# Will this change to a Trainium2 kernel pass its check?

The kernel runs 3 model parts in a row (pe, gru, lumina) on the 8 cores of one Trainium2 chip. It is written with Tile and Bass and kept as a source tree under src/, which a build step joins into one file. The check builds it, runs it in the instruction-level simulator with the race detector on, and compares the outputs with a reference. The source before the change passes.

## The change

~~~diff
--- a/src/gru/section.py
+++ b/src/gru/section.py
@@ -10,7 +10,7 @@
 BIASES = ((), (), (), (0, 1), (2, 3), (4,))
 def section(tc, a, t, k, ins, stream, tk):
     nc = tc.nc
-    s = Sems(tc, "g", own="ho yg yl yu lw fs dw fin", pe="pb pr pz pn pl pu dn fm bt yr", act="r z n da rl rp yc", dve="dv h t1 t2 zh on hb hm fy y st fi fo hr rs lf")
+    s = Sems(tc, "g", own="ho yg pl yu fs dw fin", pe="pb pr pz pn pu dn fm bt yr", act="r z n da rl rp yc", dve="dv h t1 t2 zh on hb hm fy y st fi fo hr rs lf lw yl")
     done = {}
     a.used.clear()
     with tc.tile_critical(name="gru", done=done):
@@ -71,11 +71,14 @@
         s.dn.up(mlp.spread_e(nc, a, t, stream, tk))
         s.dn.wait(nc.scalar, len(FREES) + 1)
         mlp.store_scale(nc, a, t, s)
+        s.fs.wait(nc.sync, 1)
+        for part in (1, 2):
+            tk["lw_o"] += l_load.w_o(nc, t, ins, stream, part)
         fold.second_half(nc, t, s, stream, tk, range(3, 6))
         s.bt.wait(nc.vector, 1)
         s.fs.up(fold.store(nc, a, t))
         mlp.finish_e(nc, a, t, s)
-        early = [(s.yg, ["y_g"]), (s.ho, ["hn_own"]), (s.yl, [0]), (s.yu, ["gyl", 1]), (s.lw, ["lwqkv"]), (s.fs, ["lbias", "lbv", "lwraw"]), (s.dw, ["w_down", "lw_oa"])]
+        early = [(s.yg, ["y_g"]), (s.ho, ["hn_own"]), (s.yu, ["gyl", 0, 1]), (s.fs, ["lwqkv", "lbias", "lbv", "lwraw"]), (s.dw, ["w_down"])]
         close(nc, a, s, done, "dve act pe pool", early)
 def loads(nc, t, s, ins, stream, tk):
     sp = nc.sync
--- a/src/lumina/load.py
+++ b/src/lumina/load.py
@@ -22,13 +22,14 @@
     k["lg"] += [stream.load(sp, t["lgp"][:, 64 * j : 64 * j + 64], ins[f"lumina_g_{x}n"][:].partition_broadcast(1)) for j, x in enumerate("qk")]
     k["lcs"] = [x for j, name in enumerate(("lumina_cos", "lumina_sin")) for x in rope.load(stream, sp, ins[name], t["lcs"], j, ((0, 2),))]
     return k
-def mlp_down(nc, t, ins, stream):
+def mlp_down(nc, t, ins, stream, half):
     w = ins["lumina_w_down"].rearrange("(r p m) n -> p r (m n)", r=8, m=4)
     out = t["lw_down"][:, :, :].rearrange("p (r m) n -> p r (m n)", r=8)
-    return {"lw_down": [stream.load(nc.sync, out[:, 4 * i : 4 * i + 4, :], w[:, 4 * i : 4 * i + 4, :]) for i in range(2)]}
+    four = slice(4 * half, 4 * half + 4)
+    return stream.load(nc.sync, out[:, four, :], w[:, four, :])
 def own_mod5(nc, t, every, pid):
     flat = every.rearrange("r o f -> (r o f)")[5 * c.D : 6 * c.D].unsqueeze(0)
-    nc.sync.dma_start(out=t["lm5row"][:, :], in_=flat[:, bass.ds(pid * 192, 192)])
+    nc.sync.dma_start(out=t["lm5row"][:, :], in_=flat[:, bass.ds(pid % 4 * 384, 384)])
 def gate_up(nc, t, ins, stream, i):
     name, m = ("gate", "up")[i % 2], i // 2
     w = ins["lumina_w_" + name].rearrange("(p c) n -> p c n", c=c.K)
@@ -36,8 +37,8 @@
 def w_o(nc, t, ins, stream, part):
     w = ins["lumina_w_o"].rearrange("(s d) n -> d s n", d=192)
     if part < 2:
-        return [stream.load(nc.sync, t["lw_oa"][:, i, :], w[0:128, i, :], max_dma_last_dim=SHORT) for i in range(4 * part, 4 * part + 4)]
-    return [stream.load((nc.sync, nc.gpsimd)[odd], t["lw_ob"][64 * odd : 64 * odd + 64, :, :], w[128:192, odd::2, :]) for odd in range(2)]
+        return [stream.load(nc.sync, t[f"lw_o{part}"][:, i, :], w[0:128, 4 * part + i, :], max_dma_last_dim=SHORT) for i in range(4)]
+    return [stream.load((nc.sync, nc.scalar)[odd], t["lw_ob"][64 * odd : 64 * odd + 64, :, :], w[128:192, odd::2, :]) for odd in range(2)]
 def rows(nc, t, every, stream):
     flat = every.rearrange("r o f -> (r o f)")[2 * c.D : 5 * c.D]
     return {"mod_rows": [stream.load(nc.sync, t["lmods"][:, 0:3, :], flat.rearrange("(j g f) -> g j f", j=3, g=4))]}
--- a/src/lumina/mlp.py
+++ b/src/lumina/mlp.py
@@ -3,15 +3,16 @@
 from src.lumina import config as c
 AF = mybir.ActivationFunctionType
 ALU = mybir.AluOpType
-PIECES = range(8)
+CHUNKS, STEPS = range(4), range(8)
+OUT, HALF = 384, 192
 def wires(tc):
     left = tc.alloc_semaphore("hid_left")
-    return [Wire(tc, f"hid{j}", left) for j in PIECES]
+    return [Wire(tc, f"hid{m}", left) for m in CHUNKS]
 def hidden(nc, a, t, s, stream, tk, k):
     if k == 0:
         for ticket in tk["lw_gu"]:
             stream.need(nc.tensor, ticket)
-    u, m = k // 4, k % 4
+    m, u = k // 2, k % 2
     s.sg.wait(nc.tensor, k - 1)
     s.hd.wait(nc.tensor, k - 1)
     for i, name in enumerate(("lw_gate", "lw_up")):
@@ -19,32 +20,34 @@
         for ch in range(c.K):
             last = nc.tensor.matmul(out, lhsT=t[name][:, ch, m::4], rhs=t["lh2_all"][:, :, ch, 16 * u : 16 * u + 16], start=ch == 0, stop=ch == c.K - 1)
         s.pg.up(last)
-def gate(t, k):
-    return t["lsg"][:, k % 4, 128 * (k // 4) : 128 * (k // 4) + 128]
 def silu(nc, a, t, s, k):
     s.pg.wait(nc.scalar, 2 * k + 1)
-    s.sg.up(nc.scalar.activation(gate(t, k), a.bank(2 * (k % 2), 128), AF.Silu))
+    s.sg.up(nc.scalar.activation(t["lsg"][:, k, :], a.bank(2 * (k % 2), 128), AF.Silu))
 def multiply(nc, a, t, s, k):
+    m, u = k // 2, k % 2
     s.sg.wait(nc.vector, k + 1)
     s.pg.wait(nc.vector, 2 * k + 2)
-    s.hd.up(nc.vector.tensor_tensor(out=t["lhid"][:, k, :], in0=a.bank(2 * (k % 2) + 1, 128), in1=gate(t, k), op=ALU.mult))
-def send(nc, t, s, wire, k):
-    s.hd.wait(nc.gpsimd, k + 1)
-    wire.put(nc, t["lhid_all"][:, k, :, :], t["lhid"][:, k, :], repeat="R p f -> S p R f")
-def down(nc, a, t, s, stream, tk, wire, k):
+    four = lambda x: x.unsqueeze(1).broadcast_to([128, 4, 128])
+    s.hd.up(nc.vector.tensor_tensor(out=t["lhid"][:, m, 4 * u : 4 * u + 4, :], in0=four(a.bank(2 * (k % 2) + 1, 128)), in1=four(t["lsg"][:, k, :]), op=ALU.mult))
+def send(nc, t, s, wire, m):
+    s.hd.wait(nc.gpsimd, 2 * m + 2)
+    wire.put(nc, t["lhid_all"][:, m, :, :], t["lhid"][:, m, :, :], rearrange="R p S f -> S p R f")
+def down(nc, a, t, s, stream, tk, wire, m):
     for ticket in tk["lw_down"]:
         stream.need(nc.tensor, ticket)
     wire.need(nc.tensor)
-    m = k % 4
-    for r in range(8):
-        last = nc.tensor.matmul(a.bank(4 + k // 4, 192), lhsT=t["lhid_all"][:, k, r, :], rhs=t["lw_down"][:, 4 * r + m, :], start=m + r == 0, stop=m + r == 10)
-    if m == 3:
-        s.pd.up(last)
-def finish(nc, a, t, s, u, x):
+    parts = ((0, OUT),) if m < 3 else ((0, HALF), (HALF, HALF))
+    for at, w in parts:
+        for r in range(8):
+            last = nc.tensor.matmul(a.bank(4, w, at=at), lhsT=t["lhid_all"][:, m, r, :], rhs=t["lw_down"][:, 4 * r + m, at : at + w], start=m + r == 0, stop=m + r == 10, skip_group_check=True)
+        if m == 3:
+            s.pd.up(last)
+def finish(nc, a, t, s, x):
     v = nc.vector
-    s.pd.wait(v, s.pd.count())
-    if u == 0:
-        x.need(v)
-    s.yt.wait(v, s.yt.up(v.tensor_tensor(out=t["lyt"][:, :], in0=a.bank(4 + u, 192), in1=t["lm5"][:, :], op=ALU.mult)))
-    s.y.up(v.tensor_tensor(out=t[f"ly{u}"][:, :], in0=t["lx_all"][:, u, :], in1=t["lyt"][:, :], op=ALU.add))
+    x.need(v)
+    for h in range(2):
+        cols = slice(HALF * h, HALF * h + HALF)
+        s.pd.wait(v, h + 1)
+        s.yt.wait(v, s.yt.up(v.tensor_tensor(out=t["lyt"][:, cols], in0=a.bank(4, HALF, at=HALF * h), in1=t["lm5"][:, cols], op=ALU.mult)))
+        s.y.up(v.tensor_tensor(out=t["ly"][:, cols], in0=t["lx_all"][:, cols], in1=t["lyt"][:, cols], op=ALU.add))
 
--- a/src/lumina/mod.py
+++ b/src/lumina/mod.py
@@ -54,7 +54,7 @@
     s.mr.up(nc.scalar.copy(t[f"mod{2 + i}"][:, :], a.bank(5 + i, c.W)))
 def spread_own(nc, a, t, s):
     s.m1.wait(nc.tensor, 1)
-    s.mp.up(nc.tensor.matmul(a.bank(6, 192), lhsT=t["lone"][:, :], rhs=t["lm5row"][:, :], start=True, stop=True))
+    s.mp.up(nc.tensor.matmul(a.bank(6, c.W), lhsT=t["lone"][:, :], rhs=t["lm5row"][:, :], start=True, stop=True))
     s.mp.wait(nc.scalar, s.mp.count())
-    s.mr.up(nc.scalar.copy(t["lm5"][:, :], a.bank(6, 192)))
+    s.mr.up(nc.scalar.copy(t["lm5"][:, :], a.bank(6, c.W)))
 
--- a/src/lumina/out.py
+++ b/src/lumina/out.py
@@ -1,11 +1,11 @@
 from src.common.first import to_first
-from src.lumina import config as c
-HALF, COLS = c.D // 2, c.D // 8
-def send(tc, t, u, body):
-    out = t[f"lout{u}"]
-    to_first(tc, [(lambda rank: out[:, COLS * rank : COLS * rank + COLS], t[f"ly{u}"][:, :])], [out[:, :]], f"y2_{u}", body)
-def store(nc, t, out, u, here):
+from src.lumina.mlp import OUT
+def send(tc, t, body):
+    outs = t["lout0"], t["lout1"]
+    place = lambda rank: outs[rank // 4][:, OUT * (rank % 4) : OUT * (rank % 4) + OUT]
+    to_first(tc, [(place, t["ly"][:, :])], [x[:, :] for x in outs], "y2", body)
+def store(nc, t, out, here):
     rows = out.rearrange("(n p) d -> p n d", n=2)
-    nc.sync.dma_start(out=rows[:, u, 0:HALF], in_=t[f"lout{u}"][:, 0:HALF], cond=here[0])
-    nc.scalar.dma_start(out=rows[:, u, HALF:], in_=t[f"lout{u}"][:, HALF:], cond=here[1])
+    for u, queue in enumerate((nc.sync, nc.scalar)):
+        queue.dma_start(out=rows[:, u, :], in_=t[f"lout{u}"][:, :], cond=here[u])
 
--- a/src/lumina/plan.py
+++ b/src/lumina/plan.py
@@ -26,16 +26,21 @@
     "lwqkv": ("D", 31744, (128, 6, 576), BF),
 }
 PLAN = {
-    "lw_oa": ("A", 0, (128, 8, 1536), BF),
-    "lw_ob": ("A", 24576, (128, 4, 1536), BF),
+    "lw_o0": ("A", 0, (128, 4, 1536), BF),
+    "lw_o1": ("B", 27648, (128, 4, 1536), BF),
+    "lw_ob": ("B", 39936, (128, 4, 1536), BF),
     "lw_gate": ("B", 0, (128, 12, 512), BF),
     "lw_up": ("B", 12288, (128, 12, 512), BF),
-    "lw_down": ("A", 36864, (128, 32, 192), BF),
-    "lxs": ("A", 49152, (32, 8, 192), F32),
-    "lout1": ("A", 55296, (128, 1536), BF),
+    "lw_down": ("A", 36864, (128, 32, 384), BF),
+    "lout1": ("A", 61440, (128, 1536), BF),
     "lmods": ("C", 0, (4, 4, 384), F32),
     "lgroup": ("C", 6144, (4, 128), F32),
     "lone": ("C", 6656, (1, 128), F32),
+    "lm5row": ("C", 7168, (1, 384), F32),
+    "lrb": ("C", 8704, (128, 4, 32), BF),
+    "lperm": ("C", 8960, (128, 128), F32),
+    "lxs": ("C", 9472, (128, 384), F32),
+    "lyt": ("C", 11008, (128, 384), F32),
     "mod2": ("D", 4096, (128, 384), F32),
     "mod3": ("D", 5632, (128, 384), F32),
     "mod4": ("D", 7168, (128, 384), F32),
@@ -59,21 +64,17 @@
     "lnmT": ("A", 54432, (128, 256), BF),
     "lrc": ("A", 54944, (128, 3, 256), F32),
     "lsend": ("A", 58016, (128, 8, 2, 32), BF),
-    "lrecv": ("B", 43008, (128, 8, 2, 32), BF),
-    "lrb": ("A", 60064, (128, 4, 32), BF),
-    "lmodh": ("B", 27648, (128, 384), F32),
-    "lh2": ("B", 29184, (128, 384), BF),
-    "lh2_own": ("B", 29952, (128, 12, 32), BF),
-    "lh2_all": ("B", 30720, (128, 8, 12, 32), BF),
-    "lsg": ("B", 36864, (128, 4, 256), F32),
-    "lhid": ("B", 40960, (128, 8, 128), BF),
-    "lhid_all": ("B", 44032, (128, 8, 8, 128), BF),
+    "lrecv": ("B", 52224, (128, 8, 2, 32), BF),
+    "lh2_all": ("A", 12288, (128, 8, 12, 32), BF),
+    "lsg": ("A", 18432, (128, 8, 128), F32),
+    "lhid": ("A", 22528, (128, 4, 8, 128), BF),
+    "lmodh": ("A", 30720, (128, 384), F32),
+    "lh2": ("A", 32256, (128, 384), BF),
+    "lh2_own": ("A", 33024, (128, 12, 32), BF),
+    "lhid_all": ("B", 44032, (128, 4, 8, 128), BF),
     "lout0": ("B", 60416, (128, 1536), BF),
-    "ly0": ("B", 63488, (128, 192), BF),
-    "ly1": ("B", 63872, (128, 192), BF),
-    "lyt": ("B", 64256, (128, 192), F32),
-    "lx_all": ("B", 24576, (128, 2, 192), F32),
-    "lm5": ("B", 26112, (128, 192), F32),
-    "lm5row": ("B", 26880, (1, 192), F32),
+    "ly": ("B", 63488, (128, 384), BF),
+    "lx_all": ("B", 24576, (128, 384), F32),
+    "lm5": ("B", 26112, (128, 384), F32),
 }
 
--- a/src/lumina/proj.py
+++ b/src/lumina/proj.py
@@ -12,7 +12,7 @@
         if i == 8:
             s.rb.wait(nc.tensor, 1)
         left = t["lrecv"][:, i, 0, :] if i < 8 else t["lrb"][:, i - 8, :]
-        w = t["lw_oa"][:, i, :] if i < 8 else t["lw_ob"][:, i - 8, :]
+        w = t[("lw_o0", "lw_o1", "lw_ob")[i // 4]][:, i % 4, :]
         for g in range(4):
             last = nc.tensor.matmul(a.bank(0, c.W, rows=slice(32 * g, 32 * g + 32)), lhsT=left, rhs=w[:, c.W * g : c.W * g + c.W], start=i == 0, stop=i == 11, skip_group_check=True)
     s.pj.up(last)
@@ -24,9 +24,13 @@
     s.xt.wait(v, 1)
     s.xm.up(v.tensor_tensor(out=t["lxm"][:, :], in0=t["gyl"][:, :], in1=t["lt32"][:, :], op=ALU.add))
     s.xm.wait(v, 1)
-def unfold(nc, t, s):
-    s.xm.wait(nc.scalar, 1)
-    s.rp.wait(nc.scalar, 1)
-    for g in range(4):
-        s.xs.up(nc.scalar.copy(t["lxs"][:, 2 * g : 2 * g + 2, :].rearrange("p s f -> p (s f)"), t["lxm"][32 * g : 32 * g + 32, :]))
+def permutation(nc, t, k, s):
+    cut = lambda x, pattern: x.rearrange(pattern, g=4, t=2)
+    s.pr.up(nc.vector.tensor_copy(cut(t["lperm"][:, :], "p (t g i) -> p t g i"), cut(k.ident32[:, :], "p (g t i) -> p t g i")))
+def deal(nc, a, t, s):
+    s.pr.wait(nc.tensor, 1)
+    s.xm.wait(nc.tensor, 1)
+    s.px.up(nc.tensor.matmul(a.bank(7, c.W), lhsT=t["lperm"][:, :], rhs=t["lxm"][:, :], start=True, stop=True))
+    s.px.wait(nc.scalar, 1)
+    s.xs.up(nc.scalar.copy(t["lxs"][:, :], a.bank(7, c.W)))
 
--- a/src/lumina/sections.py
+++ b/src/lumina/sections.py
@@ -9,8 +9,6 @@
     a.used.clear()
     with tc.tile_critical(name="lumina_attention", done=done):
         tk |= load.rows(nc, t, every, stream)
-        for part in (1, 2):
-            tk["lw_o"] += load.w_o(nc, t, ins, stream, part)
         rows.need(nc.tensor)
         for j in range(3):
             qkv.project(nc, a, t, s, j)
@@ -60,15 +58,16 @@
         close(nc, a, s, done, "act pe", [(s.yp, ["gyp"])])
 def project(tc, a, t, k, ins, stream, tk, heads):
     nc = tc.nc
-    s = Sems(tc, "lo", own="ho xs fin", pe="pj fm mp", act="rl rp mr", dve="rb m4 xt xm st fi fo hs hr m1")
+    s = Sems(tc, "lo", own="ho xs fin", pe="pj fm mp px", act="rl rp mr", dve="rb m4 xt xm st fi fo hs hr m1 pr")
     done = {}
     a.used.clear()
     with tc.tile_critical(name="lumina_projection", done=done):
         heads.need(nc.vector, nc.tensor)
         heads.need(nc.sync)
-        tk |= load.mlp_down(nc, t, ins, stream)
+        tk["lw_down"] = [load.mlp_down(nc, t, ins, stream, 0)]
         proj.pair_up(nc, t, s)
         s.m1.up(nc.vector.memset(t["lone"][:, :], 1.0))
+        proj.permutation(nc, t, k, s)
         proj.project(nc, a, t, s, stream, tk)
         proj.add(nc, a, t, s, stream, tk)
         ln.stats(nc, t, s, t["lxm"][:, :])
@@ -77,36 +76,26 @@
         ln.rstd(nc, t, k, s)
         ln.normalize_second(nc, t, s)
         ln.turn(nc, s, t["lh2_own"][:, :, :], t["lh2"][:, :])
-        proj.unfold(nc, t, s)
+        proj.deal(nc, a, t, s)
         mod.spread_own(nc, a, t, s)
-        warm(nc, a, t, 8)
+        warm(nc, a, t, 8, 5)
         close(nc, a, s, done, "dve pe act", [(s.ho, ["lh2_own"]), (s.xs, ["lxs"])])
-def first_tile(tc, a, t, k, stream, tk, rows, pieces, x):
+def last(tc, a, t, k, ins, stream, tk, rows, chunks, x):
     nc = tc.nc
     s = Sems(tc, "lm", own="hd y fin", pe="pg pd", act="sg", dve="yt")
     done = {}
     a.used.clear()
-    with tc.tile_critical(name="lumina_mlp_0", done=done):
-        rows.need(nc.tensor)
-        for i in range(8):
+    with tc.tile_critical(name="lumina_mlp", done=done):
+        rows.need(nc.tensor, nc.sync)
+        tk["lw_down"].append(load.mlp_down(nc, t, ins, stream, 1))
+        for i in mlp.STEPS:
             mlp.hidden(nc, a, t, s, stream, tk, i)
             mlp.silu(nc, a, t, s, i)
             mlp.multiply(nc, a, t, s, i)
-        for j in mlp.PIECES:
-            mlp.send(nc, t, s, pieces[j], j)
-        for j in range(4):
-            mlp.down(nc, a, t, s, stream, tk, pieces[j], j)
-        mlp.finish(nc, a, t, s, 0, x)
-        done[(pieces[0].left, sum(wire.n for wire in pieces))] = []
-        close(nc, a, s, done, "dve act pe", [(s.y, ["ly0"])])
-def second_tile(tc, a, t, k, stream, tk, pieces, x):
-    nc = tc.nc
-    s = Sems(tc, "ln", own="y fin", pe="pd", dve="yt")
-    done = {}
-    a.used.clear()
-    with tc.tile_critical(name="lumina_mlp_1", done=done):
-        for j in range(4, 8):
-            mlp.down(nc, a, t, s, stream, tk, pieces[j], j)
-        mlp.finish(nc, a, t, s, 1, x)
-        close(nc, a, s, done, "dve pe", [(s.y, ["ly1"])])
+        for m in mlp.CHUNKS:
+            mlp.send(nc, t, s, chunks[m], m)
+            mlp.down(nc, a, t, s, stream, tk, chunks[m], m)
+        mlp.finish(nc, a, t, s, x)
+        done[(chunks[0].left, sum(wire.n for wire in chunks))] = []
+        close(nc, a, s, done, "dve act pe", [(s.y, ["ly"])])
 
--- a/src/main.py
+++ b/src/main.py
@@ -1,9 +1,9 @@
 from src.schedule import run
 MESH = ("core_a", "core_b", "hbm")
 def input_shard_spec():
-    cols = {n: (None, MESH) for n in ("pe_w_q", "pe_w_k", "pe_w_v", "lumina_w_mod", "lumina_w_q", "lumina_w_k", "lumina_w_v", "lumina_w_gate", "lumina_w_up", "lumina_w_down")}
+    cols = {n: (None, MESH) for n in ("pe_w_q", "pe_w_k", "pe_w_v", "lumina_w_mod", "lumina_w_q", "lumina_w_k", "lumina_w_v", "lumina_w_gate", "lumina_w_up")}
     vecs = {n: (MESH,) for n in ("pe_b_q", "pe_b_k", "pe_b_v", "lumina_b_mod")}
-    return cols | vecs | {"gru_h0": (MESH, None)}
+    return cols | vecs | {"gru_h0": (MESH, None), "lumina_w_down": (None, MESH[1:])}
 def tile_stack_pe_gru_lumina_kernel(tc, ins, outs):
     run(tc, ins, outs)
 
--- a/src/schedule.py
+++ b/src/schedule.py
@@ -32,7 +32,7 @@
     tc.no_sync_barrier()
     stream = Stream(tc)
     rows, heads, rows2, x = (exchange.Wire(tc, n) for n in ("rows", "heads", "rows2", "x"))
-    pieces = mlp.wires(tc)
+    chunks = mlp.wires(tc)
     def before_mix():
         tk = front.section(tc, a, t, k, ins, stream)
         tc.no_sync_barrier()
@@ -70,14 +70,12 @@
     to_first(tc, gru_out.sends(t, y1), [y1[:, :]], "y1")
     tc.no_sync_barrier()
     sections.project(tc, a, t, k, ins, stream, tk, heads)
-    nc.sync.dma_start(out=outs[1][:, :], in_=y1[:, :], cond=pid == 0, max_dma_last_dim=2048)
     tc.no_sync_barrier()
     rows2.send(tc, (t["lh2_all"][:, :, :, :], t["lh2_own"][:, :, :]), repeat="R p q i -> S p R q i")
-    x.send(tc, *((t["lx_all"][:, u, :], t["lxs"][16 * u : 16 * u + 16, :, :]) for u in range(2)), rearrange="R j S f -> S (R j) f")
+    x.send(tc, (t["lx_all"][:, :], t["lxs"][:, :]), rearrange="R (S i) f -> S (R i) f")
     tc.no_sync_barrier()
-    l_out.send(tc, t, 0, lambda: sections.first_tile(tc, a, t, k, stream, tk, rows2, pieces, x))
+    l_out.send(tc, t, lambda: sections.last(tc, a, t, k, ins, stream, tk, rows2, chunks, x))
     tc.no_sync_barrier()
-    l_out.send(tc, t, 1, lambda: sections.second_tile(tc, a, t, k, stream, tk, pieces, x))
-    for u in range(2):
-        l_out.store(nc, t, outs[2], u, (pid == 0, pid_act == 0))
+    nc.sync.dma_start(out=outs[1][:, :], in_=y1[:, :], cond=pid == 0, max_dma_last_dim=2048)
+    l_out.store(nc, t, outs[2], (pid == 0, pid_act == 0))
 
~~~

## Review

Nothing has been printed yet besides the change itself. The change moves lumina tiles between areas A, B and C, widens w_down, and merges two MLP sections. What order of sections, exchanges and area allocations does src/schedule.py set?

~~~text
$ cat -n src/schedule.py | sed -n '1,80p'
1	from src.common import exchange
2	from src.common.arena import Arena
3	from src.common.consts import Consts
4	from src.common.first import to_first
5	from src.common.sems import Sems
6	from src.common.stream import Stream
7	from src.gru import out as gru_out
8	from src.gru import section as gru_section
9	from src.gru.plan import PLAN as GRU_PLAN
10	from src.lumina import attention_true_max as l_true_max
11	from src.lumina import load as l_load
12	from src.lumina import mlp, mod, sections
13	from src.lumina import out as l_out
14	from src.lumina.plan import EARLY as LUMINA_EARLY
15	from src.lumina.plan import PLAN as LUMINA_PLAN
16	from src.pe import attention_true_max, back, front, load, mlp_section
17	from src.pe import out as pe_out
18	from src.pe.plan import PLAN as PE_PLAN
19	def run(tc, ins, outs):
20	    nc = tc.nc
21	    Sems.start()
22	    a = Arena(nc)
23	    k = Consts(tc, a)
24	    t = a.place(PE_PLAN)
25	    a.place(LUMINA_EARLY)
26	    a.place(GRU_PLAN)
27	    a.place(LUMINA_PLAN)
28	    nc.vector.memset(t["ones"][:, :], 1.0)
29	    nc.vector.memset(t["V"][:, :, 64:128], 1.0)
30	    k.early(nc)
31	    k.sums(nc)
32	    tc.no_sync_barrier()
33	    stream = Stream(tc)
34	    rows, heads, rows2, x = (exchange.Wire(tc, n) for n in ("rows", "heads", "rows2", "x"))
35	    pieces = mlp.wires(tc)
36	    def before_mix():
37	        tk = front.section(tc, a, t, k, ins, stream)
38	        tc.no_sync_barrier()
39	        load.own_rows(nc, t, ins)
40	        pid = nc.sync.partition_id()
41	        tc.no_sync_barrier()
42	        attention_true_max.again(tc, a, t, k)
43	        return tk, (pid, nc.scalar.partition_id(), nc.gpsimd.partition_id())
44	    tk, (pid, pid_act, pid_pool) = exchange.scatter(tc, [(t["recv"][:, :, :], t["send"][:, :, :])], body=before_mix)
45	    back.section(tc, a, t, k, ins, stream, tk)
46	    every = mod.gather(tc, t)
47	    mlp_section.section(tc, a, t, k, ins, stream, tk, every)
48	    tc.no_sync_barrier()
49	    (y0_g, y0_e), y1 = pe_out.buffers(nc), gru_out.buffer(nc)
50	    flag = l_true_max.load_flag(nc, t)
51	    tc.no_sync_barrier()
52	    gru_section.section(tc, a, t, k, ins, stream, tk)
53	    tc.no_sync_barrier()
54	    to_first(tc, pe_out.send_g(t, y0_g), [y0_g[:, :]], "y0_g")
55	    pe_out.store(nc.gpsimd, y0_g, outs[0], pid_pool == 0)
56	    tc.no_sync_barrier()
57	    rows.send(tc, (t["hn_all"][:, :, :, :], t["hn_own"][:, :, :]), repeat="R p q i -> S p R q i")
58	    tc.no_sync_barrier()
59	    to_first(tc, pe_out.send_e(t, y0_e), [y0_e[:, :]], "y0_e")
60	    tc.no_sync_barrier()
61	    sections.attend(tc, a, t, k, ins, stream, tk, every, rows)
62	    pe_out.store(nc.sync, y0_e, outs[0], pid == 0)
63	    l_load.own_mod5(nc, t, every, pid)
64	    l_true_max.again(tc, a, t, k, flag)
65	    tc.no_sync_barrier()
66	    heads.send(tc, (t["lrecv"][:, :, :, :], t["lsend"][:, :, :, :]), rearrange="R p S n i -> S p R n i")
67	    tc.no_sync_barrier()
68	    sections.early_rows(tc, a, t, k, stream, tk)
69	    tc.no_sync_barrier()
70	    to_first(tc, gru_out.sends(t, y1), [y1[:, :]], "y1")
71	    tc.no_sync_barrier()
72	    sections.project(tc, a, t, k, ins, stream, tk, heads)
73	    nc.sync.dma_start(out=outs[1][:, :], in_=y1[:, :], cond=pid == 0, max_dma_last_dim=2048)
74	    tc.no_sync_barrier()
75	    rows2.send(tc, (t["lh2_all"][:, :, :, :], t["lh2_own"][:, :, :]), repeat="R p q i -> S p R q i")
76	    x.send(tc, *((t["lx_all"][:, u, :], t["lxs"][16 * u : 16 * u + 16, :, :]) for u in range(2)), rearrange="R j S f -> S (R j) f")
77	    tc.no_sync_barrier()
78	    l_out.send(tc, t, 0, lambda: sections.first_tile(tc, a, t, k, stream, tk, rows2, pieces, x))
79	    tc.no_sync_barrier()
80	    l_out.send(tc, t, 1, lambda: sections.second_tile(tc, a, t, k, stream, tk, pieces, x))
~~~

schedule.py showed the order gru, y0_g, rows, y0_e, attend, own_mod5, heads, early_rows, y1, project, rows2 and x, then the MLP. Where does the lumina plan put each tile in areas A, B, C and D, and which tiles share bytes with the moved ones?

~~~text
$ cat -n src/lumina/plan.py | sed -n '1,78p'
1	from src.common.arena import BF, F32, I32
2	EARLY = {
3	    "w_mod": ("A", 0, (128, 12, 1152), BF),
4	    "modv": ("D", 14336, (65, 384), F32),
5	    "bmod": ("D", 64512, (65, 384), BF),
6	    "lvrow": ("D", 18688, (12, 128), BF),
7	    "condb": ("D", 18944, (128, 12), BF),
8	    "lwraw": ("C", 0, (128, 3, 12, 192), BF),
9	    "lgrow": ("C", 13824, (3, 128), BF),
10	    "lcs": ("C", 14080, (128, 2, 2, 32), BF),
11	    "lcsdup": ("C", 14336, (128, 2, 2, 128), BF),
12	    "modrow": ("D", 42112, (4, 768), F32),
13	    "cosL": ("C", 15872, (128, 256), BF),
14	    "sinL": ("D", 18944, (128, 256), BF),
15	    "scaleT": ("D", 15392, (128, 12), F32),
16	    "modb": ("D", 15680, (128, 12), BF),
17	    "lbias": ("D", 3904, (128, 16), F32),
18	    "lgv": ("D", 3968, (128, 4), F32),
19	    "lraw": ("D", 4000, (128, 12), F32),
20	    "lmv": ("D", 4064, (128, 4), F32),
21	    "lbv": ("D", 64512, (1, 192), BF),
22	    "lgp": ("D", 64256, (1, 128), BF),
23	    "lgs": ("D", 3008, (1, 4), BF),
24	    "lsb": ("D", 2944, (128, 4), F32),
25	    "lflag": ("D", 2976, (1, 1), I32),
26	    "lwqkv": ("D", 31744, (128, 6, 576), BF),
27	}
28	PLAN = {
29	    "lw_oa": ("A", 0, (128, 8, 1536), BF),
30	    "lw_ob": ("A", 24576, (128, 4, 1536), BF),
31	    "lw_gate": ("B", 0, (128, 12, 512), BF),
32	    "lw_up": ("B", 12288, (128, 12, 512), BF),
33	    "lw_down": ("A", 36864, (128, 32, 192), BF),
34	    "lxs": ("A", 49152, (32, 8, 192), F32),
35	    "lout1": ("A", 55296, (128, 1536), BF),
36	    "lmods": ("C", 0, (4, 4, 384), F32),
37	    "lgroup": ("C", 6144, (4, 128), F32),
38	    "lone": ("C", 6656, (1, 128), F32),
39	    "mod2": ("D", 4096, (128, 384), F32),
40	    "mod3": ("D", 5632, (128, 384), F32),
41	    "mod4": ("D", 7168, (128, 384), F32),
42	    "lt32": ("D", 10240, (128, 384), F32),
43	    "lxm": ("D", 11776, (128, 384), F32),
44	    "lh1": ("D", 15872, (128, 192), BF),
45	    "hn_own": ("D", 27520, (128, 6, 32), BF),
46	    "hn_all": ("D", 22528, (128, 8, 6, 32), BF),
47	    "hn2": ("A", 37248, (128, 6, 256), BF),
48	    "lqg": ("A", 40320, (128, 3, 256), BF),
49	    "lsq": ("A", 41856, (128, 3, 256), BF),
50	    "lq0": ("A", 43392, (128, 3, 256), BF),
51	    "lrs": ("A", 44928, (128, 3, 256), BF),
52	    "ltmp": ("A", 46464, (128, 3, 256), BF),
53	    "lrope": ("A", 48000, (128, 3, 256), BF),
54	    "lk2": ("A", 49536, (64, 256), BF),
55	    "lV": ("A", 50048, (128, 2, 320), BF),
56	    "lP": ("A", 51328, (128, 3, 2, 256), BF),
57	    "lln": ("A", 60416, (128, 768), F32),
58	    "lnmx": ("A", 54400, (128, 4), BF),
59	    "lnmT": ("A", 54432, (128, 256), BF),
60	    "lrc": ("A", 54944, (128, 3, 256), F32),
61	    "lsend": ("A", 58016, (128, 8, 2, 32), BF),
62	    "lrecv": ("B", 43008, (128, 8, 2, 32), BF),
63	    "lrb": ("A", 60064, (128, 4, 32), BF),
64	    "lmodh": ("B", 27648, (128, 384), F32),
65	    "lh2": ("B", 29184, (128, 384), BF),
66	    "lh2_own": ("B", 29952, (128, 12, 32), BF),
67	    "lh2_all": ("B", 30720, (128, 8, 12, 32), BF),
68	    "lsg": ("B", 36864, (128, 4, 256), F32),
69	    "lhid": ("B", 40960, (128, 8, 128), BF),
70	    "lhid_all": ("B", 44032, (128, 8, 8, 128), BF),
71	    "lout0": ("B", 60416, (128, 1536), BF),
72	    "ly0": ("B", 63488, (128, 192), BF),
73	    "ly1": ("B", 63872, (128, 192), BF),
74	    "lyt": ("B", 64256, (128, 192), F32),
75	    "lx_all": ("B", 24576, (128, 2, 192), F32),
76	    "lm5": ("B", 26112, (128, 192), F32),
77	    "lm5row": ("B", 26880, (1, 192), F32),
78	}
~~~

The plan gave the byte ranges: new lw_o1 is B 27648 to 39936 and lw_ob B 39936 to 52224. Open hazards: B tenants during the GRU section, a lost wait on the nc.scalar load of lw_ob, lw_down half 1 over lsend. What does the GRU section order around these loads?

~~~text
$ cat -n src/gru/section.py | sed -n '1,80p'
1	from src.common.sems import Sems, close
2	from src.gru import config as c
3	from src.gru import drive, load, out, recur
4	from src.lumina import fold, ln
5	from src.lumina import load as l_load
6	from src.pe import mlp
7	FREES = (5,)
8	FIRST_HALVES = ((), (), (0,), (1, 2), (3, 4), (5,))
9	SECOND_HALVES = ((), (), (), (0,), (1,), (2,))
10	BIASES = ((), (), (), (0, 1), (2, 3), (4,))
11	def section(tc, a, t, k, ins, stream, tk):
12	    nc = tc.nc
13	    s = Sems(tc, "g", own="ho yg yl yu lw fs dw fin", pe="pb pr pz pn pl pu dn fm bt yr", act="r z n da rl rp yc", dve="dv h t1 t2 zh on hb hm fy y st fi fo hr rs lf")
14	    done = {}
15	    a.used.clear()
16	    with tc.tile_critical(name="gru", done=done):
17	        e = iter(range(mlp.M))
18	        for b in range(6):
19	            drive.all_rows(nc, a, t, s, stream, tk, b)
20	        for step in range(c.STEPS):
21	            for gate in (0, 2, 1):
22	                if step == 0:
23	                    drive.share(nc, a, t, s, stream, tk, 0, gate)
24	                recur.state_share(nc, a, t, s, stream, tk, step, gate)
25	            if step + 1 < c.STEPS:
26	                drive.share(nc, a, t, s, stream, tk, step + 1, 0)
27	                down_e(nc, a, t, s, e, 1)
28	                for gate in (2, 1):
29	                    drive.share(nc, a, t, s, stream, tk, step + 1, gate)
30	            if step == 0:
31	                mlp.turn_back(nc, a, t, k, s)
32	            else:
33	                down_e(nc, a, t, s, e, 2)
34	            bias = fold.biases(nc, a, t, stream, tk, BIASES[step])
35	        s.bt.up(bias)
36	        out.last(nc, a, t, s, stream, tk)
37	        nc.scalar.preload_act_table_set("sigmoid_and_others")
38	        for b in (1, 3, 5):
39	            drive.store_all(nc, a, t, s, b)
40	        for step in range(c.STEPS):
41	            recur.gates(nc, a, t, s, step)
42	            if step == 0:
43	                mlp.store_rows(nc, a, t, s, 0)
44	            fold.first_half(nc, t, s, stream, tk, FIRST_HALVES[step])
45	        nc.scalar.preload_act_table_set("natural_log_exp_and_others")
46	        drive.first_state(nc, t, s, stream, tk)
47	        for b in (0, 2, 4):
48	            drive.store_all(nc, a, t, s, b)
49	        for step in range(c.STEPS):
50	            recur.products(nc, a, t, s, step)
51	            recur.next_state(nc, t, s, step)
52	            if step == 0:
53	                mlp.store_rows(nc, a, t, s, 1)
54	                loads(nc, t, s, ins, stream, tk)
55	            if step == 4:
56	                out.residual(nc, t, s, stream, tk)
57	            fold.second_half(nc, t, s, stream, tk, SECOND_HALVES[step])
58	        out.add_last(nc, a, t, s)
59	        s.yl.wait(nc.vector, 1)
60	        ln.stats(nc, t, s, t["gy4"][:, :])
61	        down_e(nc, a, t, s, e, 3)
62	        ln.mix(nc, a, t, k, s, 2)
63	        down_e(nc, a, t, s, e, 6)
64	        ln.unmix(nc, a, t, s, 2)
65	        ln.rstd(nc, t, k, s)
66	        ln.normalize(nc, t, s, t["lh1"][:, :], t["gy4"][:, :])
67	        ln.turn(nc, s, t["hn_own"][:, :, :], t["lh1"][:, :])
68	        out.unfold(nc, a, t, s)
69	        out.store_unfolded(nc, a, t, s)
70	        s.dw.up(down_e(nc, a, t, s, e, mlp.M))
71	        s.dn.up(mlp.spread_e(nc, a, t, stream, tk))
72	        s.dn.wait(nc.scalar, len(FREES) + 1)
73	        mlp.store_scale(nc, a, t, s)
74	        fold.second_half(nc, t, s, stream, tk, range(3, 6))
75	        s.bt.wait(nc.vector, 1)
76	        s.fs.up(fold.store(nc, a, t))
77	        mlp.finish_e(nc, a, t, s)
78	        early = [(s.yg, ["y_g"]), (s.ho, ["hn_own"]), (s.yl, [0]), (s.yu, ["gyl", 1]), (s.lw, ["lwqkv"]), (s.fs, ["lbias", "lbv", "lwraw"]), (s.dw, ["w_down", "lw_oa"])]
79	        close(nc, a, s, done, "dve act pe pool", early)
80	def loads(nc, t, s, ins, stream, tk):
~~~

The diff puts the new nc.sync wait for fs before the last fold.second_half and fold.store in program order; the nc.scalar half of lw_ob has no fs wait, but line 72 of the listing has nc.scalar wait for dn. How do Arena areas, banks, whole and touched relate tiles to memory?

~~~text
$ cat -n src/common/arena.py | sed -n '1,50p'
1	from concourse import mybir
2	BF = mybir.dt.bfloat16
3	F32 = mybir.dt.float32
4	I32 = mybir.dt.int32
5	SIZE = {BF: 2, F32: 4, I32: 4}
6	REGIONS = {"A": (0, 65536), "B": (65536, 65536), "C": (131072, 16384), "D": (147456, 65344)}
7	TOTAL = 212800
8	BANK = 512
9	class Tensors(dict):
10	    def __init__(self, used):
11	        super().__init__()
12	        self.used = used
13	    def __getitem__(self, name):
14	        self.used.add(name)
15	        return super().__getitem__(name)
16	class Arena:
17	    def __init__(self, nc):
18	        self.nc = nc
19	        base = -(-nc.sbuf_base // 32) * 32
20	        self.slab = nc.alloc_sbuf_tensor("arena_slab", [128, TOTAL], mybir.dt.uint8)
21	        self.base = base
22	        self.pairs = [nc.alloc_psum_tensor(f"banks{2 * i}{2 * i + 1}", [128, 2 * BANK], F32) for i in range(4)]
23	        self.used = set()
24	        self.t = Tensors(self.used)
25	    def place(self, plan):
26	        for name, (region, offset, shape, dtype) in plan.items():
27	            start, room = REGIONS[region]
28	            size = SIZE[dtype]
29	            for n in shape[1:]:
30	                size *= n
31	            assert offset % 32 == 0 and offset + size <= room, (name, offset, size, room)
32	            assert name not in self.t, name
33	            self.t[name] = self.nc.alloc_sbuf_tensor_at(name, list(shape), dtype, offset=self.base + start + offset)
34	        return self.t
35	    def bank(self, i, cols=BANK, rows=slice(0, 128), at=0):
36	        start = BANK * (i % 2) + at
37	        assert start + cols <= 2 * BANK
38	        self.used.add(i // 2)
39	        return self.pairs[i // 2][rows, start : start + cols]
40	    def bank_bf(self, i, cols=2 * BANK, rows=slice(0, 128), at=0):
41	        return self.bank(i, cols // 2, rows, at // 2).bitcast(BF)
42	    def whole(self, *names):
43	        out = []
44	        for n in names:
45	            x = self.pairs[n] if isinstance(n, int) else dict.__getitem__(self.t, n)
46	            out.append(x[tuple(slice(None) for _ in x.shape)])
47	        return out
48	    def touched(self, *but):
49	        names = [n for n in self.used if n not in but]
50	        return self.whole(*sorted(names, key=str))
~~~

Arena placed tiles at raw offsets, integer names are bank pairs, and touched lists what a section used. The GRU section now loads lw_o1 and lw_ob into B 27648 to 52224. Which GRU tiles lie in those bytes?

~~~text
$ cat -n src/gru/plan.py | sed -n '1,28p'
1	from src.common.arena import BF, F32
2	PLAN = {
3	    "w_in": ("B", 0, (128, 6, 2304), BF),
4	    "w_back": ("B", 27648, (128, 6, 2304), BF),
5	    "gw_o": ("B", 55296, (128, 6, 768), BF),
6	    "gy4": ("D", 27136, (128, 192), BF),
7	    "gb4": ("D", 27904, (128, 192), BF),
8	    "gxT": ("D", 38656, (128, 8, 96), BF),
9	    "gsel": ("D", 40192, (97, 6, 32), BF),
10	    "gdrz": ("D", 55296, (97, 1536), BF),
11	    "gdn": ("D", 25600, (97, 768), BF),
12	    "gh": ("D", 40960, (128, 192), F32),
13	    "gh0": ("D", 41728, (128, 192), BF),
14	    "gon": ("D", 42112, (128, 192), F32),
15	    "gst": ("D", 43008, (128, 6, 112), BF),
16	    "gst0": ("D", 44352, (128, 6, 32), BF),
17	    "ghb": ("D", 44736, (128, 192), BF),
18	    "gr": ("D", 45312, (128, 192), F32),
19	    "gz": ("D", 46080, (128, 192), F32),
20	    "gt": ("D", 49152, (128, 192), F32),
21	    "gn": ("D", 49920, (128, 192), F32),
22	    "gx4": ("D", 50688, (128, 192), BF),
23	    "gb_o": ("D", 51200, (1, 768), BF),
24	    "gpick": ("D", 52736, (128, 2, 128), BF),
25	    "gzh": ("D", 58368, (128, 192), F32),
26	    "gyp": ("D", 61440, (64, 768), BF),
27	    "gyl": ("D", 14336, (128, 384), BF),
28	}
~~~

The GRU plan put w_back at B 27648 to 55296, so lw_o1 and lw_ob overwrite it inside the GRU section. What do the wires send, raise and wait for, with which semaphores and local completion?

~~~text
$ cat -n src/common/exchange.py | sed -n '1,31p'
1	ALL = [list(range(8))]
2	def nothing():
3	    return None
4	def scatter(tc, pairs, pattern="R p S f -> S p R f", body=nothing):
5	    with tc.collective(replica_groups=ALL, shared_outs=[r for r, _ in pairs], sems=len(pairs)) as cc:
6	        made = body()
7	        for (recv, send), sem in zip(pairs, cc.sems):
8	            n = cc.remote_dma_broadcast_einops(recv, send, remote_sem=sem, rearrange=pattern)
9	            cc.wait_inc(sem, n, acquire=[recv])
10	    return made
11	def gather(tc, recv, send, pattern="R p f -> S p R f", hold=False, body=nothing):
12	    with tc.collective(replica_groups=ALL, shared_outs=[recv], sems=1) as cc:
13	        body()
14	        n = cc.remote_dma_broadcast_einops(recv, send, remote_sem=cc.sems[0], repeat=pattern)
15	        return cc.wait_inc(cc.sems[0], n, acquire=[recv], block_collective=hold)
16	class Wire:
17	    def __init__(self, tc, name, left=None):
18	        self.name, self.n = name, 0
19	        self.came, self.left = tc.alloc_semaphore(f"{name}_came"), left or tc.alloc_semaphore(f"{name}_left")
20	    def put(self, nc, recv, send, **pattern):
21	        nc.gpsimd.remote_dma_broadcast_einops(recv, send, remote_sem=self.came, local_sem=self.left, **pattern)
22	        self.n += 16
23	    def send(self, tc, *pairs, **pattern):
24	        done = {}
25	        with tc.tile_critical(name=f"send_{self.name}", done=done):
26	            for recv, send in pairs:
27	                self.put(tc.nc, recv, send, **pattern)
28	            done[(self.left, self.n)] = list({x.tensor.name: x.tensor.ap() for pair in pairs for x in pair}.values())
29	    def need(self, *engines):
30	        for engine in engines:
31	            engine.wait_ge(self.came, self.n)
~~~

Each put counts 16 on came and left. Part 2 of w_o now rests on dn for nc.scalar and on fs, behind bt, for nc.sync. Who reads w_back, lw_oa, lw_ob, lrb, lxs, y1 and lsend anywhere in src/?

~~~text
$ grep -rnE 'w_back|w_in"|lw_o|lrb|"lxs|lxm|lsend|lmodh|lm5|lw_down|lone|lyt|_buffer|def buffer|y1|gw_o' src
src/pe/front.py:11:        K3 x2 V2a x3 V2b k1 k2 s0 Q1a V3a s1 s2 w0 Q1b k3 s3 w1 V3b y1 q1 s4 w2 V4 w3 s5 w4 s6 w5 Q2a s7 s8 w6 Q2b
src/pe/front.py:16:         Y0 X1 x2 k0 x3 X2 q0 X3 Z0 k1 k2 k3 y1 q1 Y1 Z1 d0 y2 Y2 Z2 q2 d1 d2 d3 d4"""
src/pe/out.py:3:def buffers(nc):
src/gru/drive.py:14:        for ticket in tk["w_in"]:
src/gru/drive.py:19:        last = pe.matmul(out, lhsT=t["gxT"][:, q, :], rhs=t["w_in"][:, q, at : at + BLOCK], start=q == 0, stop=q == c.K - 1)
src/gru/recur.py:14:                stream.need(pe, tk["w_back"][q // 2])
src/gru/recur.py:18:            last = pe.matmul(out, lhsT=state[:, q, :], rhs=t["w_back"][:, q, at + c.W * g : at + c.W * g + c.W],
src/gru/section.py:78:        early = [(s.yg, ["y_g"]), (s.ho, ["hn_own"]), (s.yl, [0]), (s.yu, ["gyl", 1]), (s.lw, ["lwqkv"]), (s.fs, ["lbias", "lbv", "lwraw"]), (s.dw, ["w_down", "lw_oa"])]
src/gru/section.py:82:    tk["lw_o"] = []
src/gru/section.py:90:    tk["lw_o"] += l_load.w_o(nc, t, ins, stream, 0)
src/gru/plan.py:3:    "w_in": ("B", 0, (128, 6, 2304), BF),
src/gru/plan.py:4:    "w_back": ("B", 27648, (128, 6, 2304), BF),
src/gru/plan.py:5:    "gw_o": ("B", 55296, (128, 6, 768), BF),
src/gru/load.py:6:    w = ins["gru_w_in"].rearrange("(c p) n -> p c n", p=128)
src/gru/load.py:7:    return {"w_in": [stream.load(nc.sync, t["w_in"][:, 3 * m : 3 * m + 3, :], w[:, 3 * m : 3 * m + 3, :]) for m in range(2)]}
src/gru/load.py:9:    return {"w_back": chunked(ins["gru_w_back"], t["w_back"], stream, nc.sync, 3)}
src/gru/load.py:17:    k = {"gw_o": chunked(ins["gru_w_o"], t["gw_o"], stream, sp, 1)}
src/gru/out.py:17:            last = pe.matmul(half(a, n), lhsT=t["gst"][:, q, 0:64], rhs=t["gw_o"][:, q, at : at + w], start=False, stop=q == c.K - 1, skip_group_check=True)
src/gru/out.py:24:    for ticket in tk["gw_o"]:
src/gru/out.py:30:            last = nc.tensor.matmul(a.bank(0, c.W, rows=slice(32 * g, 32 * g + 32)), lhsT=t["gst"][:, q, 64:96], rhs=t["gw_o"][:, q, c.W * g : c.W * g + c.W], start=q == 0, stop=q == c.K - 1, skip_group_check=True)
src/gru/out.py:53:def buffer(nc):
src/gru/out.py:54:    return nc.dram_tensor("y1_all", [c.STEPS * 128, c.D], BF)
src/schedule.py:49:    (y0_g, y0_e), y1 = pe_out.buffers(nc), gru_out.buffer(nc)
src/schedule.py:66:    heads.send(tc, (t["lrecv"][:, :, :, :], t["lsend"][:, :, :, :]), rearrange="R p S n i -> S p R n i")
src/schedule.py:70:    to_first(tc, gru_out.sends(t, y1), [y1[:, :]], "y1")
src/schedule.py:73:    nc.sync.dma_start(out=outs[1][:, :], in_=y1[:, :], cond=pid == 0, max_dma_last_dim=2048)
src/schedule.py:76:    x.send(tc, *((t["lx_all"][:, u, :], t["lxs"][16 * u : 16 * u + 16, :, :]) for u in range(2)), rearrange="R j S f -> S (R j) f")
src/lumina/proj.py:6:        last = nc.vector.tensor_copy(t["lrb"][64 * odd : 64 * odd + 64, :, :], t["lrecv"][64:128, odd::2, 1, :])
src/lumina/proj.py:9:    for ticket in tk["lw_o"]:
src/lumina/proj.py:14:        left = t["lrecv"][:, i, 0, :] if i < 8 else t["lrb"][:, i - 8, :]
src/lumina/proj.py:15:        w = t["lw_oa"][:, i, :] if i < 8 else t["lw_ob"][:, i - 8, :]
src/lumina/proj.py:25:    s.xm.up(v.tensor_tensor(out=t["lxm"][:, :], in0=t["gyl"][:, :], in1=t["lt32"][:, :], op=ALU.add))
src/lumina/proj.py:31:        s.xs.up(nc.scalar.copy(t["lxs"][:, 2 * g : 2 * g + 2, :].rearrange("p s f -> p (s f)"), t["lxm"][32 * g : 32 * g + 32, :]))
src/lumina/sections.py:13:            tk["lw_o"] += load.w_o(nc, t, ins, stream, part)
src/lumina/sections.py:39:        nc.vector.memset(t["lsend"][0:64, :, 1, :], 0.0)
src/lumina/sections.py:50:        close(nc, a, s, done, "dve act pe", [(s.sd, ["lsend"])], [every])
src/lumina/sections.py:71:        s.m1.up(nc.vector.memset(t["lone"][:, :], 1.0))
src/lumina/sections.py:74:        ln.stats(nc, t, s, t["lxm"][:, :])
src/lumina/sections.py:83:        close(nc, a, s, done, "dve pe act", [(s.ho, ["lh2_own"]), (s.xs, ["lxs"])])
src/lumina/sections.py:111:        close(nc, a, s, done, "dve pe", [(s.y, ["ly1"])])
(68 lines in all)
~~~

The grep showed w_back read in recur.py line 18 on the PE, before the last bias that raises bt. Does fold.second_half or fold.store need anything from nc.sync?

~~~text
$ cat -n src/lumina/fold.py | sed -n '1,41p'
1	from concourse import mybir
2	from src.lumina import config as c
3	AF = mybir.ActivationFunctionType
4	ALU = mybir.AluOpType
5	BIASES = ((0, 0, 128, 0), (1, 192, 128, 0), (2, 128, 64, 0), (2, 320, 64, 64))
6	def head_vectors(nc, a, t, k, s, stream, tk):
7	    for ticket in tk["lg"]:
8	        stream.need(nc.tensor, ticket)
9	    s.gt.up(nc.tensor.transpose(a.bank_bf(0, 4, at=160)[:, 0:3], t["lgrow"][:, :], k.ident[0:3, 0:3]))
10	def weight(t, ch, at, m):
11	    return t["lwraw"][:, at // 192, ch, at % 192 : at % 192 + m]
12	def biases(nc, a, t, stream, tk, parts):
13	    for ticket in tk["lqkv"] if parts else ():
14	        stream.need(nc.tensor, ticket)
15	    last = None
16	    for col, at, m, p in (BIASES[i] for i in parts if i < len(BIASES)):
17	        for ch in range(c.K):
18	            last = nc.tensor.matmul(a.bank(4, 1, rows=slice(p, p + m), at=100 + col), lhsT=weight(t, ch, at, m), rhs=t["modb"][:, ch : ch + 1], start=ch == 0, stop=ch == c.K - 1, skip_group_check=True)
19	    for ch in range(c.K if len(BIASES) in parts else 0):
20	        last = nc.tensor.matmul(a.bank(4, 192, rows=slice(0, 1), at=256), lhsT=t["modb"][:, ch : ch + 1], rhs=weight(t, ch, 384, 192), start=ch == 0, stop=ch == c.K - 1, skip_group_check=True)
21	    return last
22	def store_gains(nc, a, t, s):
23	    s.gt.wait(nc.vector, 1)
24	    nc.vector.tensor_copy(t["lgv"][:, 0:3], a.bank_bf(0, 4, at=160)[:, 0:3])
25	def store(nc, a, t):
26	    nc.vector.tensor_copy(t["lbias"][:, 0:3], a.bank(4, 3, at=100))
27	    return nc.vector.tensor_copy(t["lbv"][:, :], a.bank(4, 192, rows=slice(0, 1), at=256))
28	def folded(t, q):
29	    return t["lwqkv"][:, q, :].rearrange("p (m n) -> p m n", m=3)
30	def first_half(nc, t, s, stream, tk, chunks):
31	    for q in chunks:
32	        for ticket in tk["lqkv"]:
33	            stream.need(nc.scalar, ticket)
34	        s.lf.up(nc.scalar.activation(folded(t, q), t["lwraw"][:, :, q, :], AF.Copy, scale=t["scaleT"][:, q : q + 1]))
35	def second_half(nc, t, s, stream, tk, chunks):
36	    v = nc.vector
37	    for q in chunks:
38	        for ticket in tk["lqkv"]:
39	            stream.need(v, ticket)
40	        s.lf.wait(v, q + 1)
41	        s.lw.up(v.scalar_tensor_tensor(folded(t, q), t["lwraw"][:, :, c.K1 + q, :], t["scaleT"][:, c.K1 + q : c.K1 + q + 1], folded(t, q), ALU.mult, ALU.add))
~~~

fold.py showed no wait in fold.store itself (section.py line 75 has nc.vector wait for bt before it), while biases and second_half wait for the lqkv tickets, which section.py line 34 already uses before the place of the new fs wait. In the changed down, the PE writes columns 192 to 383 of bank 4 while finish reads columns 0 to 191. Does the simulator or its race detector in lib report bank collisions, and at which granularity?

~~~text
$ grep -rnE '[Cc]ollision|PSUM_COLL|same_bank|psum_bank_conflict|bank_conflict' lib/concourse
(library or docs, not printed)
~~~

The lib grep pointed to race_detector.pyi line 48. Does that check count a PE write against a DVE read of other columns?

~~~text
$ cat -n lib/concourse/race_detector.pyi | sed -n '1,80p'
(library or docs, not printed)
~~~

race_detector.pyi lines 44 to 49 make PsumBankConflict a RaceCondition; among its cases are two engines in the same PSUM bank and the same 32-partition quadrant without an order between them, where a read counts too and the bytes need not overlap; whether it is always on was not shown. In the old MLP, on which banks did down write while finish read?

~~~text
$ cat -n src/lumina/mlp.py | sed -n '1,49p'
1	from concourse import mybir
2	from src.common.exchange import Wire
3	from src.lumina import config as c
4	AF = mybir.ActivationFunctionType
5	ALU = mybir.AluOpType
6	PIECES = range(8)
7	def wires(tc):
8	    left = tc.alloc_semaphore("hid_left")
9	    return [Wire(tc, f"hid{j}", left) for j in PIECES]
10	def hidden(nc, a, t, s, stream, tk, k):
11	    if k == 0:
12	        for ticket in tk["lw_gu"]:
13	            stream.need(nc.tensor, ticket)
14	    u, m = k // 4, k % 4
15	    s.sg.wait(nc.tensor, k - 1)
16	    s.hd.wait(nc.tensor, k - 1)
17	    for i, name in enumerate(("lw_gate", "lw_up")):
18	        out = a.bank(2 * (k % 2) + i, 128).rearrange("p (s i) -> p s i", s=8)
19	        for ch in range(c.K):
20	            last = nc.tensor.matmul(out, lhsT=t[name][:, ch, m::4], rhs=t["lh2_all"][:, :, ch, 16 * u : 16 * u + 16], start=ch == 0, stop=ch == c.K - 1)
21	        s.pg.up(last)
22	def gate(t, k):
23	    return t["lsg"][:, k % 4, 128 * (k // 4) : 128 * (k // 4) + 128]
24	def silu(nc, a, t, s, k):
25	    s.pg.wait(nc.scalar, 2 * k + 1)
26	    s.sg.up(nc.scalar.activation(gate(t, k), a.bank(2 * (k % 2), 128), AF.Silu))
27	def multiply(nc, a, t, s, k):
28	    s.sg.wait(nc.vector, k + 1)
29	    s.pg.wait(nc.vector, 2 * k + 2)
30	    s.hd.up(nc.vector.tensor_tensor(out=t["lhid"][:, k, :], in0=a.bank(2 * (k % 2) + 1, 128), in1=gate(t, k), op=ALU.mult))
31	def send(nc, t, s, wire, k):
32	    s.hd.wait(nc.gpsimd, k + 1)
33	    wire.put(nc, t["lhid_all"][:, k, :, :], t["lhid"][:, k, :], repeat="R p f -> S p R f")
34	def down(nc, a, t, s, stream, tk, wire, k):
35	    for ticket in tk["lw_down"]:
36	        stream.need(nc.tensor, ticket)
37	    wire.need(nc.tensor)
38	    m = k % 4
39	    for r in range(8):
40	        last = nc.tensor.matmul(a.bank(4 + k // 4, 192), lhsT=t["lhid_all"][:, k, r, :], rhs=t["lw_down"][:, 4 * r + m, :], start=m + r == 0, stop=m + r == 10)
41	    if m == 3:
42	        s.pd.up(last)
43	def finish(nc, a, t, s, u, x):
44	    v = nc.vector
45	    s.pd.wait(v, s.pd.count())
46	    if u == 0:
47	        x.need(v)
48	    s.yt.wait(v, s.yt.up(v.tensor_tensor(out=t["lyt"][:, :], in0=a.bank(4 + u, 192), in1=t["lm5"][:, :], op=ALU.mult)))
49	    s.y.up(v.tensor_tensor(out=t[f"ly{u}"][:, :], in0=t["lx_all"][:, u, :], in1=t["lyt"][:, :], op=ALU.add))
~~~

The old mlp.py lines 40 to 48 showed each half of the output in its own bank, 4 and 5, read after its last matmul. The changed halves share bank 4. Does the run report a bank conflict between the PE and nc.vector?

## Verdict

1. The change moves lw_o1 and lw_ob onto w_back (B 27648 to 55296). w_back is read at recur.py line 18 on the PE. The nc.sync loads wait for fs, behind bt; the nc.scalar load waits for dn (section.py line 72), raised after those matmuls. Closed.
2. fold.store (fold.py lines 25 to 27) holds no wait of its own and runs on nc.vector after the wait for bt. The lqkv tickets that biases and second_half wait for are already in use at section.py line 34, so their loads were issued before the fs wait, which closes no cycle here.
3. lhid_all (B 44032 to 52224) lies on lw_ob. A peer sends after rows2, hence after this core's projection. lw_down half 1 (A 49152 to 61440) lies on lsend (A 58016); nc.sync waits for rows2, which peers send after receiving heads. Closed.
4. Before, down wrote banks 4 and 5, and finish read one after its last matmul (mlp.py lines 40 to 48). Now both halves lie in bank 4: pd rises after columns 0 to 191, and nc.vector reads them while the PE still issues eight matmuls into columns 192 to 383. Nothing orders these. race_detector.pyi lines 44 to 49 count unordered accesses of two engines to the same bank and 32-partition quadrant, whatever their bytes, as a RaceCondition. This weighs most and likely fires.
5. Open: pid % 4 and the (S i) pattern.

Forecast: data race.

## The check

~~~text
tile_stack_pe_gru_lumina.py: 49 modules, 2275 lines
E   concourse.bass_interp.WorkerRaceCondition: Worker process crashed during simulation: 1 (exit code 1), 3 (exit code 1), 4 (exit code 1), 5 (exit code 1), 6 (exit code 1), 7 (exit code 1), 8 (exit code 1)
E   Worker 1 raised bass_rust.PsumBankConflict: PSUM bank conflict (core 0): DVE READ(banks45) and the earlier PE WRITE(banks45) both use PSUM bank 4, partitions 0-31, and nothing orders them: the earlier instruction is PE instruction #2253 and engine DVE is only synchronized with PE instructions through #2249. Two engines may not access one 2048-byte PSUM bank within the same 32-partition quadrant at the same time, reads included and whether or not their bytes overlap (here partitions 0-127 on PE and 0-127 on DVE): the bank is one single-ported RAM per partition and the hardware does not arbitrate. On trn2 the NEFF runs to completion and NRT reports TRAINIUM_NC_ERROR_TYPE_PSUM_COLLISION (NRT_EXEC_COMPLETED_WITH_ERR, code 1004), a colliding read can return corrupted data and a colliding Activation or DVE write is mostly dropped; measured for every pairing of a PE write, an Activation read or write and a DVE read or write in one block, clean across quadrants and across banks. Order the two with a semaphore wait, or put them on different banks. (neuron-cc's scheduler fences such pairs,
E   Prior Instruction I-5511 :  PE Matmult out=[dt.float32@banks45_set+192:[[1024, 128], [1, 192]]] in=[dt.bfloat16@timed_kernel/lw_down_224_set+5952:[[12288, 128], [1, 192]], dt.bfloat16@timed_kernel/lhid_all_264_set+3456:[[4096, 128], [1, 128]]] start_tensor_calc=False stop_tensor_calc=False tile_size=(128, 128) tile_position=(0, 0)  layer=timed_kernel
E   Current Instruction I-5518 : DVE TensorTensor wait:S[PE_88]>=410 out=[dt.float32@timed_kernel/lyt_233_set:[[384, 128], [1, 192]]] in=[dt.float32@banks45_set:[[1024, 128], [1, 192]], dt.float32@timed_kernel/lm5_268_set:[[384, 128], [1, 192]]] op=AluOpType.mult  update:S[dve_0]++1 layer=timed_kernel
E   Prior WRITE AP: PhysicalAccessPattern(ap=[[1024, 128], [1, 192]], offset=192, dtype=dt.float32, dynamic_ap_info=None, memref='banks45', memsetref='banks45_set', shape_register=None, bass_ap=None)
E   Current READ AP: PhysicalAccessPattern(ap=[[1024, 128], [1, 192]], offset=0, dtype=dt.float32, dynamic_ap_info=None, memref='banks45', memsetref='banks45_set', shape_register=None, bass_ap=None)
E   Prior Instruction Traceback:
E     File "test_sim_stack_pe_gru_lumina.py", line 1161, in test_tile_stack_pe_gru_lumina
E       _rtest()
E     File "test_sim_stack_pe_gru_lumina.py", line 867, in test_tile_stack_pe_gru_lumina
E       _ret = tile_stack_pe_gru_lumina_kernel(tc, ins, outs)
E     File "src/main.py:8, in tile_stack_pe_gru_lumina_kernel
E       schedule__run(tc, ins, outs)
E     File "src/schedule.py:77, in schedule__run
E       lumina_out__send(tc, t, lambda: lumina_sections__last(tc, a, t, k, ins, stream, tk, rows2, chunks, x))
E     File "src/lumina/out.py:6, in lumina_out__send
E       common_first__to_first(tc, [(place, t["ly"][:, :])], [x[:, :] for x in outs], "y2", body)
E     File "src/common/first.py:13, in common_first__to_first
E       body()
E     File "src/schedule.py:77, in <lambda>
E       lumina_out__send(tc, t, lambda: lumina_sections__last(tc, a, t, k, ins, stream, tk, rows2, chunks, x))
E     File "src/lumina/sections.py:97, in lumina_sections__last
E       lumina_mlp__down(nc, a, t, s, stream, tk, chunks[m], m)
E     File "src/lumina/mlp.py:42, in lumina_mlp__down
E       last = nc.tensor.matmul(a.bank(4, w, at=at), lhsT=t["lhid_all"][:, m, r, :], rhs=t["lw_down"][:, 4 * r + m, at : at + w], start=m + r == 0, stop=m + r == 10, skip_group_check=True)
E   Current Instruction Traceback:
E     File "test_sim_stack_pe_gru_lumina.py", line 1161, in test_tile_stack_pe_gru_lumina
E       _rtest()
E     File "test_sim_stack_pe_gru_lumina.py", line 867, in test_tile_stack_pe_gru_lumina
E       _ret = tile_stack_pe_gru_lumina_kernel(tc, ins, outs)
E     File "src/main.py:8, in tile_stack_pe_gru_lumina_kernel
E       schedule__run(tc, ins, outs)
E     File "src/schedule.py:77, in schedule__run
E       lumina_out__send(tc, t, lambda: lumina_sections__last(tc, a, t, k, ins, stream, tk, rows2, chunks, x))
E     File "src/lumina/out.py:6, in lumina_out__send
E       common_first__to_first(tc, [(place, t["ly"][:, :])], [x[:, :] for x in outs], "y2", body)
E     File "src/common/first.py:13, in common_first__to_first
E       body()
E     File "src/schedule.py:77, in <lambda>
E       lumina_out__send(tc, t, lambda: lumina_sections__last(tc, a, t, k, ins, stream, tk, rows2, chunks, x))
...
E       lumina_mlp__finish(nc, a, t, s, x)
E     File "src/lumina/mlp.py:51, in lumina_mlp__finish
E       s.yt.wait(v, s.yt.up(v.tensor_tensor(out=t["lyt"][:, cols], in0=a.bank(4, lumina_mlp__HALF, at=lumina_mlp__HALF * h), in1=t["lm5"][:, cols], op=lumina_mlp__ALU.mult)))
E   (The other workers' errors are in this exception's `raised`, and on stderr.)
1 failed
~~~

## Finding the cause

The run did report it: a PE write to columns 192 on of bank 4, mlp.py line 42, and a DVE read of columns 0 on in finish, line 51, with nothing between them; the build took pid % 4 and (S i). How do the lines of down and finish stand in the changed mlp.py?

~~~text
$ cat -n src/lumina/mlp.py | sed -n '1,53p'
1	from concourse import mybir
2	from src.common.exchange import Wire
3	from src.lumina import config as c
4	AF = mybir.ActivationFunctionType
5	ALU = mybir.AluOpType
6	CHUNKS, STEPS = range(4), range(8)
7	OUT, HALF = 384, 192
8	def wires(tc):
9	    left = tc.alloc_semaphore("hid_left")
10	    return [Wire(tc, f"hid{m}", left) for m in CHUNKS]
11	def hidden(nc, a, t, s, stream, tk, k):
12	    if k == 0:
13	        for ticket in tk["lw_gu"]:
14	            stream.need(nc.tensor, ticket)
15	    m, u = k // 2, k % 2
16	    s.sg.wait(nc.tensor, k - 1)
17	    s.hd.wait(nc.tensor, k - 1)
18	    for i, name in enumerate(("lw_gate", "lw_up")):
19	        out = a.bank(2 * (k % 2) + i, 128).rearrange("p (s i) -> p s i", s=8)
20	        for ch in range(c.K):
21	            last = nc.tensor.matmul(out, lhsT=t[name][:, ch, m::4], rhs=t["lh2_all"][:, :, ch, 16 * u : 16 * u + 16], start=ch == 0, stop=ch == c.K - 1)
22	        s.pg.up(last)
23	def silu(nc, a, t, s, k):
24	    s.pg.wait(nc.scalar, 2 * k + 1)
25	    s.sg.up(nc.scalar.activation(t["lsg"][:, k, :], a.bank(2 * (k % 2), 128), AF.Silu))
26	def multiply(nc, a, t, s, k):
27	    m, u = k // 2, k % 2
28	    s.sg.wait(nc.vector, k + 1)
29	    s.pg.wait(nc.vector, 2 * k + 2)
30	    four = lambda x: x.unsqueeze(1).broadcast_to([128, 4, 128])
31	    s.hd.up(nc.vector.tensor_tensor(out=t["lhid"][:, m, 4 * u : 4 * u + 4, :], in0=four(a.bank(2 * (k % 2) + 1, 128)), in1=four(t["lsg"][:, k, :]), op=ALU.mult))
32	def send(nc, t, s, wire, m):
33	    s.hd.wait(nc.gpsimd, 2 * m + 2)
34	    wire.put(nc, t["lhid_all"][:, m, :, :], t["lhid"][:, m, :, :], rearrange="R p S f -> S p R f")
35	def down(nc, a, t, s, stream, tk, wire, m):
36	    for ticket in tk["lw_down"]:
37	        stream.need(nc.tensor, ticket)
38	    wire.need(nc.tensor)
39	    parts = ((0, OUT),) if m < 3 else ((0, HALF), (HALF, HALF))
40	    for at, w in parts:
41	        for r in range(8):
42	            last = nc.tensor.matmul(a.bank(4, w, at=at), lhsT=t["lhid_all"][:, m, r, :], rhs=t["lw_down"][:, 4 * r + m, at : at + w], start=m + r == 0, stop=m + r == 10, skip_group_check=True)
43	        if m == 3:
44	            s.pd.up(last)
45	def finish(nc, a, t, s, x):
46	    v = nc.vector
47	    x.need(v)
48	    for h in range(2):
49	        cols = slice(HALF * h, HALF * h + HALF)
50	        s.pd.wait(v, h + 1)
51	        s.yt.wait(v, s.yt.up(v.tensor_tensor(out=t["lyt"][:, cols], in0=a.bank(4, HALF, at=HALF * h), in1=t["lm5"][:, cols], op=ALU.mult)))
52	        s.y.up(v.tensor_tensor(out=t["ly"][:, cols], in0=t["lx_all"][:, cols], in1=t["lyt"][:, cols], op=ALU.add))
~~~

The lines showed pd raised at line 44 after each half of the last chunk, and both halves in bank 4 (lines 42 and 51). hidden uses banks 0 to 3 (line 19), and bank 5 held the second output before the change. With each half in a bank of its own, does the whole check pass?

The message names a PE write to columns 192 on of bank 4 (down, mlp.py line 42) and a DVE read of columns 0 to 191 of the same bank (finish, line 51), with the DVE synchronized only through PE instruction 2249 while the write is instruction 2253. For m == 3, down raises pd after the eight matmuls of the first half (line 44) and goes on with eight matmuls of the second. Before its first read, finish waits for x (line 47) and the first pd (line 50), not for the second. By the message, unordered accesses of two engines to one bank within one quadrant conflict whatever their bytes, so disjoint columns do not help. The change set this off by replacing banks 4 and 5 (4 + k // 4 before) with bank 4 for both halves, while keeping the early read.

~~~diff
--- a/src/lumina/mlp.py
+++ b/src/lumina/mlp.py
@@ -36,10 +36,9 @@
     for ticket in tk["lw_down"]:
         stream.need(nc.tensor, ticket)
     wire.need(nc.tensor)
-    parts = ((0, OUT),) if m < 3 else ((0, HALF), (HALF, HALF))
-    for at, w in parts:
+    for h in range(2):
         for r in range(8):
-            last = nc.tensor.matmul(a.bank(4, w, at=at), lhsT=t["lhid_all"][:, m, r, :], rhs=t["lw_down"][:, 4 * r + m, at : at + w], start=m + r == 0, stop=m + r == 10, skip_group_check=True)
+            last = nc.tensor.matmul(a.bank(4 + h, HALF), lhsT=t["lhid_all"][:, m, r, :], rhs=t["lw_down"][:, 4 * r + m, HALF * h : HALF * h + HALF], start=m + r == 0, stop=m + r == 10, skip_group_check=True)
         if m == 3:
             s.pd.up(last)
 def finish(nc, a, t, s, x):
@@ -48,6 +47,6 @@
     for h in range(2):
         cols = slice(HALF * h, HALF * h + HALF)
         s.pd.wait(v, h + 1)
-        s.yt.wait(v, s.yt.up(v.tensor_tensor(out=t["lyt"][:, cols], in0=a.bank(4, HALF, at=HALF * h), in1=t["lm5"][:, cols], op=ALU.mult)))
+        s.yt.wait(v, s.yt.up(v.tensor_tensor(out=t["lyt"][:, cols], in0=a.bank(4 + h, HALF), in1=t["lm5"][:, cols], op=ALU.mult)))
         s.y.up(v.tensor_tensor(out=t["ly"][:, cols], in0=t["lx_all"][:, cols], in1=t["lyt"][:, cols], op=ALU.add))
 
~~~

The check likely passes: the DVE reads bank 4 while the PE fills bank 5, and reads bank 5 after the second pd. The early finish of the first half stays. What follows in the run, the sends to the first core, the stores and the output comparison, has not been seen.

~~~text
tile_stack_pe_gru_lumina.py: 49 modules, 2274 lines
Relative error of output 0 in the simulator: 3.136e-03
Relative error of output 1 in the simulator: 4.228e-03
Relative error of output 2 in the simulator: 4.836e-03
1 passed
~~~

The fix was run again with one part left out at a time (lines of the changed kernel):
- src/lumina/mlp.py:39: needed; without it: E   NameError: name 'h' is not defined
- src/lumina/mlp.py:42: needed; without it: E   NameError: name 'w' is not defined
- src/lumina/mlp.py:51: needed; without it: E   AssertionError: relative error 1.335002e-01 > 2e-2 in output 2

## Why

In the changed src/lumina/mlp.py both column halves of the output lay in PSUM bank 4. For m == 3, down raised pd after the matmuls into columns 0 to 191, then issued eight into columns 192 to 383. finish waited for x and the first pd, then read the first half on the DVE. The run reported PsumBankConflict: the DVE was synchronized through PE instruction 2249, the write was 2253. With the second half in bank 5, the pd waits kept and the matmuls of chunks 0 to 2 split, the check passed; no run separates bank and split.

Output halves in banks 4 and 5, each read after a pd raised by its own last matmul, held before the change and in the version that passed; two halves in bank 4, with such a wait each, failed although their columns were disjoint.

Read before the verdict: src/schedule.py:1-80, src/lumina/plan.py:1-78, src/gru/section.py:1-80, src/common/arena.py:1-50, src/gru/plan.py:1-28, src/common/exchange.py:1-31, src/lumina/fold.py:1-41, lib/concourse/race_detector.pyi:1-80, src/lumina/mlp.py:1-49.
